# Will this change to a Trainium2 kernel pass its check?

The kernel runs 3 model parts in a row (pe, gru, lumina) on the 8 cores of one Trainium2 chip. It is written with Tile and Bass and kept as a source tree under src/, which a build step joins into one file. The check builds it, runs it in the instruction-level simulator with the race detector on, and compares the outputs with a reference. The source before the change passes.

## The change

~~~diff
--- a/src/pe/layer.py
+++ b/src/pe/layer.py
@@ -55,6 +55,7 @@
     attention.run(k, projected, s, after_maxes)
     read = mod.keep(k, k.mod)
     k.pe.after(k.dve, read)
+    k.x.departed(k.sp, k.x.sent)
     for key, out, in_ in down[4:]:
         k.stream.push(key, out, in_, [(k.pe, k.mod)])
     h2 = output.run(k, own[0].mark, lambda count: warm(k, banks.of("warm_wo"), count))
~~~

## Review

The change adds one line to src/pe/layer.py, a call of k.x.departed with k.sp and k.x.sent between the after call and the pushes of down. What surrounds that line, and what runs before and after it in the layer?

~~~text
$ cat -n src/pe/layer.py | sed -n '1,80p'
1	from src.common import banks, consts, tables, vectors
2	from src.common.lines import Batch
3	from src.common.warm import warm
4	from src.gru import layer as gru_layer
5	from src.lumina import layer as lumina_layer
6	from src.lumina import load as lumina_load
7	from src.lumina import mod
8	from src.pe import attention, first, load, mlp, output, project
9	from src.pe.config import TILES
10	class Loads:
11	    def __init__(self, k):
12	        tc = k.tc
13	        self.early, self.late, self.consts, self.qkv = (Batch(tc, n) for n in ("early", "late", "consts", "qkv"))
14	        self.angles, self.own = Batch(tc, "angles"), Batch(tc, "own")
15	        self.x = [Batch(tc, f"x{t}") for t in range(TILES)]
16	def start(k):
17	    loads = Loads(k)
18	    load.x_and_weights(k, loads.x, loads.qkv)
19	    consts.load(k, loads.consts)
20	    tables.use(k, tables.GATES)
21	    vectors.load_early(k, loads.early)
22	    load.angles(k, loads.angles)
23	    vectors.load_late(k, loads.late)
24	    return loads
25	def run(k):
26	    nc, sb = k.nc, k.sb
27	    loads = start(k)
28	    loads.x[TILES - 1].done(k.sp)
29	    up, down = load.up_weights(k), load.down_weights(k)
30	    for key, out, in_ in (*load.output_weights(k), *up[:6]):
31	        k.stream.push(key, out, in_)
32	    projected, s = first.run(k, loads)
33	    k.pe.after(k.act, projected.tables)
34	    k.cols = vectors.turn(k, loads.late, project.BANK_SPARE)
35	    silu = mod.condition(k, (k.pool, k.cols))
36	    own = []
37	    def load_behind_projections():
38	        k.sp.after(k.pe, projected.last)
39	        k.sp.after(k.pe, projected.turns[2, 0].turned)
40	        k.sp.after(k.dve, projected.turns[2, 0].raw)
41	        k.pool.after(k.dve, projected.turns[2, 0].raw)
42	        k.sp.after(k.pool, k.pool.mark(nc.gpsimd.memset(sb.pe_xo[:, 1], 0.0)))
43	        load.own_rows(k, loads.own)
44	        for key, out, in_ in (*lumina_load.mod_weights(k), *up[6:], *down[:4]):
45	            k.stream.push(key, out, in_)
46	    projected.late[1] = load_behind_projections
47	    def after_maxes():
48	        own.append(output.Own(k, loads.own, s.max_ring.read[s.max_ring.count - 1]))
49	        def column(j):
50	            k.mod = mod.columns(k, silu, (j,))
51	        calls = [lambda j=j: column(j) for j in range(9)]
52	        for i, call in enumerate(own[0].calls()):
53	            calls.insert(2 * i, call)
54	        return calls
55	    attention.run(k, projected, s, after_maxes)
56	    read = mod.keep(k, k.mod)
57	    k.pe.after(k.dve, read)
58	    for key, out, in_ in down[4:]:
59	        k.stream.push(key, out, in_, [(k.pe, k.mod)])
60	    h2 = output.run(k, own[0].mark, lambda count: warm(k, banks.of("warm_wo"), count))
61	    tables.use(k, tables.GELU)
62	    mod.send(k, read, h2)
63	    act, x2_mark = mlp.up(k, h2)
64	    tables.use(k, tables.GATES)
65	    for line in (k.act, k.dve):
66	        k.x.departed(line, k.x.sent)
67	    gru_layer.prefetch(k, lumina_load.projection_weights(k))
68	    lumina_layer.prefetch_early(k)
69	    k.gains = mod.gains(k)
70	    entry = gru_layer.Entry(k, gru_layer.small_loads(k, [(k.pe, k.wo_done)]))
71	    angles = lumina_layer.Angles(k)
72	    return mlp.down(k, act, x2_mark, entry.chunk), entry, angles
~~~

Where in src/ is departed defined and called, and where is the count sent written or read?

~~~text
$ grep -rnE 'departed|\bsent\b' src
src/pe/layer.py:66:        k.x.departed(line, k.x.sent)
src/schedule.py:62:        k.x.departed(k.pool, k.x.sent)
src/common/exchange.py:4:        self.left, self.sent = tc.alloc_semaphore("exchange_left"), 0
src/common/exchange.py:11:        self.sent += self.nc.gpsimd.remote_dma_broadcast_local_sem_inc
src/common/exchange.py:13:        return self.sent
src/common/exchange.py:23:    def departed(self, line, sent):
src/common/exchange.py:24:        if line.seen.get("left", 0) < sent:
src/common/exchange.py:25:            line.e.wait_ge(self.left, sent)
src/common/exchange.py:26:            line.seen["left"] = sent
src/lumina/reduce.py:9:    k.x.departed(line, k.send_free)
src/lumina/mlp.py:30:    k.send_free = k.x.sent
~~~

The departed method is in src/common/exchange.py lines 23 to 26, and sent grows on line 11; layer.py calls it for k.act and k.dve on line 66, after mlp.up. What does the whole exchange class do, and how does it count a send and its arrival?

~~~text
$ cat -n src/common/exchange.py | sed -n '1,60p'
1	class Exchange:
2	    def __init__(self, tc, nc):
3	        self.tc, self.nc = tc, nc
4	        self.left, self.sent = tc.alloc_semaphore("exchange_left"), 0
5	        self.came = {}
6	    def send(self, key, dst, src, behind=None, **pattern):
7	        if behind:
8	            self.arrived(*behind)
9	        sem = self.tc.alloc_semaphore(f"came_{key}")
10	        self.nc.gpsimd.remote_dma_broadcast_einops(dst, src, sem, self.left, **pattern)
11	        self.sent += self.nc.gpsimd.remote_dma_broadcast_local_sem_inc
12	        self.came[key] = (sem, 16)
13	        return self.sent
14	    def gather(self, key, dst, src, behind=None):
15	        return self.send(key, dst, src, behind, repeat="R p f -> S p R f")
16	    def scatter(self, key, dst, src, behind=None):
17	        return self.send(key, dst, src, behind, rearrange="R p S f -> S p R f")
18	    def arrived(self, line, key):
19	        sem, value = self.came[key]
20	        if line.seen.get(key, 0) < value:
21	            line.e.wait_ge(sem, value)
22	            line.seen[key] = value
23	    def departed(self, line, sent):
24	        if line.seen.get("left", 0) < sent:
25	            line.e.wait_ge(self.left, sent)
26	            line.seen["left"] = sent
~~~

The output stage runs after the added line and is given own[0].mark, and its sends, if any, may share the left semaphore. What does src/pe/output.py issue, on which engines, and does it send through k.x?

~~~text
$ cat -n src/pe/output.py | sed -n '1,80p'
1	from src.common import banks, consts, norm, vectors
2	from src.common.names import ALU, P
3	from src.pe.config import EPS, KC, OWN, WIDTH
4	BANKS, BANK_B, BANKS_OWN, BANKS_NORM, BANKS_NORM_B = (banks.of(name) for name in ("wo", "wo_b", "own", "norm", "norm_b"))
5	A, B = slice(0, P), slice(P, OWN)
6	class Own:
7	    def __init__(self, k, batch, free):
8	        self.k = k
9	        batch.done(k.pe)
10	        k.pe.after(*free)
11	    def calls(self):
12	        return [lambda i=i: self.quarter(i) for i in range(4)]
13	    def quarter(self, i):
14	        k, nc, sb, half = self.k, self.k.nc, self.k.sb, i // 2
15	        ps = sb.bank_bf(BANKS_OWN[half])[:, 0 : 4 * OWN].rearrange("p (k t) -> p k t", k=4)
16	        for c in (2 * i, 2 * i + 1):
17	            nc.tensor.transpose(ps[:, c % 4, 0:P], sb.pe_xo[:, 0, c * P : (c + 1) * P], sb.k_ident[:, :])
18	            inst = nc.tensor.transpose(ps[:, c % 4, P:OWN], sb.pe_xo[:, 1, c * P : (c + 1) * P], sb.k_ident[:, 0:32])
19	        if i % 2:
20	            k.dve.after(k.pe, k.pe.mark(inst))
21	            k.dve.after(k.pool, k.cols)
22	            rows = slice(4 * half, 4 * half + 4)
23	            bias = sb.v_bols[:, rows].unsqueeze(2).broadcast_to([P, 4, OWN])
24	            self.mark = k.dve.mark(nc.vector.tensor_tensor(out=sb.pe_x2e[:, rows], in0=ps, in1=bias, op=ALU.add))
25	def first_tokens(k, x_mark):
26	    nc, sb = k.nc, k.sb
27	    for j in range(2):
28	        k.x.arrived(k.pe, f"mix{j}")
29	    for i in range(2):
30	        k.stream.wait(k.pe, f"w_o{i}")
31	    k.pe.after(k.dve, x_mark)
32	    k.dve.after(k.dve, x_mark)
33	    read, parts = {}, []
34	    for m in range(KC):
35	        ps = sb.bank(BANKS[m % 4])[:, 0:P]
36	        k.pe.after(k.dve, read.get(m - 4))
37	        for r in range(KC):
38	            inst = nc.tensor.matmul(ps, lhsT=sb.w_o[:, r, m * P : (m + 1) * P], rhs=sb.pe_mixall[:, r, A], start=(r == 0), stop=(r == KC - 1))
39	        k.dve.after(k.pe, k.pe.mark(inst))
40	        x = sb.pe_x2e[:, m, A]
41	        read[m] = k.dve.mark(nc.vector.scalar_tensor_tensor(out=x, in0=ps, scalar=vectors.col(k, "pe_ls_a", m), in1=x, op0=ALU.mult, op1=ALU.add))
42	        k.act.after(k.dve, read[m])
43	        parts.append((sb.pe_x2b[:, m, A], k.act, k.act.mark(nc.scalar.copy(sb.pe_x2b[:, m, A], x))))
44	    return read[KC - 1], parts
45	def last_tokens(k):
46	    nc, sb = k.nc, k.sb
47	    k.x.arrived(k.pe, "mix2")
48	    n = OWN - P
49	    ps = sb.bank(BANK_B)[:, 0 : KC * n].rearrange("p (m t) -> p m t", t=n)
50	    for m in range(KC):
51	        for r in range(KC):
52	            w = sb.w_o[:, r, m * P : (m + 1) * P]
53	            inst = nc.tensor.matmul(ps[:, m], lhsT=w, rhs=sb.pe_mixall[:, r, B], start=m + r == 0, stop=r == KC - 1, skip_group_check=True)
54	    k.wo_done = k.pe.mark(inst)
55	    k.dve.after(k.pe, k.wo_done)
56	    x, t, scale = sb.pe_x2e[:, :, B], sb.pe_cb[:, :, :], vectors.col(k, "pe_ls_a", 0, KC).unsqueeze(2).broadcast_to([P, KC, n])
57	    k.dve.chain(nc.vector.tensor_mul(t, ps, scale))
58	    mark = k.dve.mark(nc.vector.tensor_add(x, t, x))
59	    k.act.after(k.dve, mark)
60	    return mark, (k.act, k.act.mark(nc.scalar.copy(sb.pe_x2b[:, :, B], x)))
61	def run(k, x_mark, warm):
62	    sb, eps = k.sb, consts.eps(k, EPS)
63	    mark, parts = first_tokens(k, x_mark)
64	    (last_mark, rounded), ready = last_tokens(k), []
65	    first = norm.feature_norm(
66	        k, sb.pe_x2e[:, :, A], mark, parts, sb.pe_c[:, :, :], sb.pe_sq[:, :, A], sb.pe_rstd[:, 1, A], sb.pe_rstd[:, 0, A], KC, P, WIDTH,
67	        eps, BANKS_NORM, sb.pe_h2[:, :, A], lambda i: vectors.col(k, "pe_g_m", i), lambda i: vectors.col(k, "pe_b_m", i),
68	    )
69	    next(first)
70	    last = norm.short_norm(
71	        k, last_mark, sb.pe_x2e[:, :, B], sb.pe_x2b[:, :, B], rounded, sb.pe_cb[:, :, :], sb.pe_sq[:, :, B], sb.pe_rstd[:, 1, B], sb.pe_rstd[:, 0, B], KC, OWN - P,
72	        WIDTH, eps, BANKS_NORM_B, sb.pe_h2[:, :, B], vectors.col(k, "pe_g_m", 0, KC), vectors.col(k, "pe_b_m", 0, KC), lambda i, m: ready.append((k.dve, m)),
73	    )
74	    next(last)
75	    next(first)
76	    warm(3)
77	    next(last)
78	    warm(5)
79	    marks = norm.finish(first)
80	    norm.finish(last)
~~~

Line 11 of src/common/exchange.py grows sent, and which sends come before line 58 of layer.py is not yet shown. Where in src/ are the methods of k.x used, and where is the object made?

~~~text
$ grep -rnE '\bk\.x\b|Exchange|exchange\.' src
src/main.py:4:from src.common.exchange import Exchange
src/main.py:18:        self.stream, self.x = Stream(tc, self.sp), Exchange(tc, nc)
src/pe/output.py:28:        k.x.arrived(k.pe, f"mix{j}")
src/pe/output.py:47:    k.x.arrived(k.pe, "mix2")
src/pe/layer.py:66:        k.x.departed(line, k.x.sent)
src/pe/attention.py:79:        k.x.scatter(f"mix{j}", sb.pe_mixall[:, :, own : own + each], sb.pe_mix[:, :, own : own + each])
src/schedule.py:38:        k.x.arrived(k.pool, "nall")
src/schedule.py:49:        k.x.arrived(k.pool, "att1")
src/schedule.py:55:        k.x.arrived(k.sp, "h2b")
src/schedule.py:62:        k.x.departed(k.pool, k.x.sent)
src/common/results.py:11:        k.x.send(key, self.buf[:, at : at + n], src, repeat="R p f -> S R p f")
src/common/results.py:15:            k.x.arrived(line, key)
src/common/exchange.py:1:class Exchange:
src/lumina/reduce.py:9:    k.x.departed(line, k.send_free)
src/lumina/reduce.py:17:    k.x.scatter(f"{key}{half}", dst, k.sb.l_send[:, :, chunks].rearrange("p s m t -> p s (m t)"), (k.pool, behind))
src/lumina/reduce.py:21:    k.x.arrived(k.pe, f"{key}{half}")
src/lumina/output.py:37:        k.x.gather(f"h2{'ab'[half]}", sb.l_h2all[:, :, chunks].rearrange("p r c t -> p r (c t)"), sb.l_h2[:, chunks].rearrange("p c t -> p (c t)"), (k.pool, "att1"))
src/lumina/mlp.py:16:            k.x.arrived(k.pe, ("h2a", "h2b")[c // 6])
src/lumina/mlp.py:30:    k.send_free = k.x.sent
src/lumina/project.py:57:    k.x.arrived(k.pe, "nall")
src/lumina/mod.py:35:    k.x.gather("mod", k.sb.l_mod[:, :, :], k.sb.l_modown[:, :])
src/lumina/mod.py:38:    k.x.arrived(k.dve, "mod")
src/lumina/enter.py:29:    k.x.gather("nall", sb.l_nall[:, :, :, :].rearrange("p r c t -> p r (c t)"), sb.l_nT[:, :, :].rearrange("p c t -> p (c t)"), (k.pool, "mod"))
~~~

The k.x uses show three sends, mix0 to mix2, in src/pe/attention.py line 79, and the gather of mod in src/lumina/mod.py line 35 follows without a behind. Three hazards arise: the left count at the new wait could be met by the mod increment, k.sp could block loads that a scatter needs, and the down loads could be late or overlap. What orders the mod gather?

~~~text
$ cat -n src/lumina/mod.py | sed -n '1,60p'
1	from src.common import banks, vectors
2	from src.common.names import ACT, P
3	from src.lumina.config import GAIN_A, GAIN_M, KC, SHIFT_A
4	BANK = banks.of("mod")
5	def vector(k, which, c=0, count=1):
6	    at = KC * which + c
7	    return k.sb.l_mod[:, :, :].rearrange("p r j -> p (r j)")[:, at : at + count]
8	def condition(k, cols):
9	    nc, sb = k.nc, k.sb
10	    cond = vectors.col(k, "lumina_cond", 0, KC)
11	    k.act.after(*cols)
12	    k.pool.after(*cols)
13	    k.pool.after(k.act, k.act.mark(nc.scalar.activation(out=sb.l_th[:, :], in_=cond, func=ACT.Tanh, scale=0.5)))
14	    k.pool.chain(nc.gpsimd.tensor_mul(sb.l_c0[:, :], sb.l_th[:, :], cond))
15	    k.pool.chain(nc.gpsimd.tensor_add(sb.l_c0[:, :], sb.l_c0[:, :], cond))
16	    return k.pool.mark(nc.gpsimd.tensor_scalar_mul(sb.l_silu[:, :], sb.l_c0[:, :], 0.5))
17	def chunk(k, j, silu):
18	    nc, sb = k.nc, k.sb
19	    k.pe.after(k.pool, silu)
20	    for i in range(3):
21	        k.stream.wait(k.pe, f"l_mod{i}")
22	    for c in range(KC):
23	        inst = nc.tensor.matmul(sb.bank(BANK)[:, j : j + 1], lhsT=sb.l_w_mod[:, c, j * P : (j + 1) * P], rhs=sb.l_silu[:, c : c + 1], start=(c == 0), stop=(c == KC - 1))
24	    return inst
25	def columns(k, silu, blocks):
26	    for j in blocks:
27	        inst = chunk(k, j, silu)
28	    return k.pe.mark(inst)
29	def keep(k, mark):
30	    k.dve.after(k.pe, mark)
31	    return k.dve.mark(k.nc.vector.tensor_add(k.sb.l_modown[:, :], k.sb.bank(BANK)[:, 0:9], vectors.col(k, "lumina_b_mod", 0, 9)))
32	def send(k, read, past):
33	    for line, m in (*past, (k.dve, read)):
34	        k.pool.after(line, m)
35	    k.x.gather("mod", k.sb.l_mod[:, :, :], k.sb.l_modown[:, :])
36	def gains(k):
37	    nc, sb = k.nc, k.sb
38	    k.x.arrived(k.dve, "mod")
39	    nc.vector.tensor_copy(sb.l_sh[:, :], vector(k, SHIFT_A, 0, KC))
40	    nc.vector.tensor_scalar_add(sb.l_g1[:, :], vector(k, GAIN_A, 0, KC), 1.0)
41	    return k.dve.mark(nc.vector.tensor_scalar_add(sb.l_g2[:, :], vector(k, GAIN_M, 0, KC), 1.0))
~~~

Line 11 of exchange.py adds to sent at each send, so at the added line sent holds the sends made inside attention.run. How does src/pe/attention.py make its scatters, and what orders them on their engine?

~~~text
$ cat -n src/pe/attention.py | sed -n '1,80p'
1	from src.common import banks, softmax, tables
2	from src.common.names import AXIS, P
3	from src.pe.config import CHUNKS, SCALE, TILES
4	PIECES = ((0, 512), (512, 768))
5	BANKS_MAX, BANKS_SCORE, BANKS_OUT, BANKS_EARLY = banks.of("max")[::2], banks.of("score"), banks.of("out"), banks.of("tile")
6	JOBS = [(j, h) for j in range(len(CHUNKS)) for h in range(2)]
7	SPARE = 9
8	EARLY = 2
9	LATER = (1, 3)
10	class State:
11	    def __init__(self, k):
12	        self.max_ring, self.score_ring = softmax.Pass(BANKS_MAX), softmax.Pass(BANKS_SCORE)
13	        self.early_ring = softmax.Pass(BANKS_EARLY)
14	        self.rows, self.scored, self.weighed, self.inverse, self.divided = {}, {}, {}, {}, {}
15	        self.first, self.maxes, row = [], [], None
16	        for i, job in enumerate(JOBS):
17	            first, second, finish = max_units(k, self, job, self.early_ring if i < EARLY else self.max_ring)
18	            self.first += first if i < EARLY else []
19	            units = second if i < EARLY else first + second
20	            self.maxes += [units[0], *([row] if row else []), *units[1:]]
21	            row = finish
22	        self.maxes.append(row)
23	    def early(self, k, count):
24	        for _ in range(count):
25	            self.first.pop(0)()
26	def max_units(k, s, job, ring):
27	    sb, nc = k.sb, k.nc
28	    j, h = job
29	    _, _, t0, n, _, _ = CHUNKS[j]
30	    tiles = n // P
31	    m, marks = sb.pe_m1[:, h, 0:tiles], []
32	    def unit(t, i):
33	        k0, width = PIECES[i]
34	        softmax.max_unit(k, (ring, s.max_ring)[i], sb.pe_qa[:, h, t0 + t * P : t0 + (t + 1) * P], sb.pe_ka[:, h], k0, width, sb.pe_m2[:, h, t, i : i + 1])
35	        if (t, i) == (tiles - 1, 1):
36	            k.dve.after(*s.max_ring.read[s.max_ring.count - 1])
37	            marks.append(k.dve.mark(nc.vector.reduce_max(out=m, in_=sb.pe_m2[:, h, 0:tiles], axis=AXIS.X)))
38	    def finish():
39	        s.rows[job] = softmax.max_rows(k, m, marks[0], tiles, s.max_ring, sb.pe_qa[64:65, h, t0 : t0 + n], k.dve)
40	    return [lambda t=t: unit(t, 0) for t in range(tiles)], [lambda t=t: unit(t, 1) for t in range(tiles)], finish
41	def units_of(job):
42	    tiles = 512 // CHUNKS[job[0]][3]
43	    return [(job, t, tiles) for t in range(0, TILES, tiles)]
44	def score(k, s, job, t, tiles):
45	    sb, (j, h) = k.sb, job
46	    _, _, t0, n, _, _ = CHUNKS[j]
47	    probs = (sb.pe_PT0, sb.pe_PT1)[h]
48	    if t == 0:
49	        k.pe.after(k.dve, s.rows[job])
50	    free = (k.pe, s.weighed.get((j - 1, h, t + tiles - 1)))
51	    keys = [sb.pe_ka[:, h, u * P : (u + 1) * P] for u in range(t, t + tiles)]
52	    s.scored[job, t] = softmax.score_unit(k, s.score_ring, sb.pe_qa[:, h, t0 : t0 + n], keys, n, SCALE, probs[:, t : t + tiles, 0:n], free)
53	def value(k, s, job, t, tiles):
54	    sb, (j, h) = k.sb, job
55	    n = CHUNKS[j][3]
56	    probs = (sb.pe_PT0, sb.pe_PT1)[h]
57	    if t == 0:
58	        k.pe.after(k.dve, s.divided.get((j - 1, h)))
59	    for u in range(t, t + tiles):
60	        s.weighed[j, h, u] = softmax.value_unit(k, sb.bank(BANKS_OUT[h])[:, 0:n], sb.pe_va[:, u, h * P : h * P + P], probs[:, u, 0:n], s.scored[job, t], u == 0, u == TILES - 1)
61	def invert(k, s, job):
62	    sb, (j, h) = k.sb, job
63	    n = CHUNKS[j][3]
64	    mine, sums = softmax.halves(h == 1)
65	    k.act.after(k.pe, s.weighed[j, h, TILES - 1])
66	    k.act.after(k.dve, s.divided.get((j - 1, h)))
67	    k.act.chain(softmax.log(k, sb.pe_ln[mine, 0:n], sb.bank(BANKS_OUT[h])[sums, 0:n]))
68	    s.inverse[job] = k.act.mark(softmax.inverse(k, sb.pe_rl[mine, 0:n], sb.pe_ln[mine, 0:n]))
69	def divide(k, s, job):
70	    sb, (j, h) = k.sb, job
71	    _, _, _, n, each, own = CHUNKS[j]
72	    mine = softmax.halves(h == 1)[0]
73	    src = sb.bank(BANKS_OUT[h])[mine, 0:n].rearrange("p (c w) -> p c w", w=each)
74	    rec = sb.pe_rl[mine, 0:n].rearrange("p (c w) -> p c w", w=each)
75	    k.dve.after(k.act, s.inverse[job])
76	    s.divided[job] = k.dve.mark(k.nc.vector.tensor_mul(sb.pe_mix[mine, :, own : own + each], src, rec))
77	    if h == 1:
78	        k.pool.after(k.dve, s.divided[job])
79	        k.x.scatter(f"mix{j}", sb.pe_mixall[:, :, own : own + each], sb.pe_mix[:, :, own : own + each])
80	def begin(k, p, n):
~~~

The wait on left is met by local increments of remote_dma_broadcast, whose count per send is remote_dma_broadcast_local_sem_inc. Where in lib/concourse is that name and the broadcast defined or simulated?

~~~text
$ grep -rnE 'local_sem_inc|def remote_dma_broadcast|remote_dma_broadcast_einops' lib/concourse
(library or docs, not printed)
~~~

mod.send waits on its past marks and on the vector mark of mod.keep, then gathers with no behind. The past argument is h2, which output.run returns. Lines 1 to 80 of src/pe/output.py end at norm.finish(last). What does run return, and so which engine marks stand before the mod gather?

~~~text
$ cat -n src/pe/output.py | sed -n '76,95p'
76	    warm(3)
77	    next(last)
78	    warm(5)
79	    marks = norm.finish(first)
80	    norm.finish(last)
81	    return [marks[0], marks[1], ready[-1]]
~~~

The pushes of down[4:] stand behind the new wait. What does mlp.up in src/pe/mlp.py wait for, and could a pe instruction ahead of the mod gather need a load that stands behind the new wait?

~~~text
$ cat -n src/pe/mlp.py | sed -n '1,70p'
1	from src.common import banks, vectors
2	from src.common.names import ACT, ALU, P
3	from src.pe.config import HIDDEN, KC, OWN
4	from src.pe.plan import DN_HEAD
5	HC = HIDDEN // P
6	BANKS, BANKS_DOWN, BANKS_ROWS = banks.of("up"), banks.of("down"), banks.of("rows0")
7	def up(k, ready):
8	    nc, sb = k.nc, k.sb
9	    act = {}
10	    for line, mark in ready:
11	        k.pe.after(line, mark)
12	    for j in range(HC):
13	        ps = sb.bank(BANKS[j % 8])[:, 0:OWN]
14	        if j % 4 == 0:
15	            k.stream.wait(k.pe, f"w_up{j // 4}")
16	        k.pe.after(k.act, act.get(j - 8))
17	        for c in range(KC):
18	            inst = nc.tensor.matmul(ps, lhsT=sb.w_up[:, j // 4, c, (j % 4) * P : (j % 4 + 1) * P], rhs=sb.pe_h2[:, c], start=(c == 0), stop=(c == KC - 1))
19	        k.act.after(k.pe, k.pe.mark(inst))
20	        act[j] = k.act.mark(nc.scalar.activation(out=sb.pe_hid[:, j], in_=ps, func=ACT.Gelu_apprx_tanh, bias=vectors.col(k, "pe_b_up", j), scale=1.0))
21	        if j % 4 == 3:
22	            k.up_done[j // 4] = k.pe.n
23	    bias = sb.v_bdls[:, :].unsqueeze(2).broadcast_to([P, KC, OWN])
24	    k.dve.after(*ready[-1])
25	    k.x2_moved = k.dve.mark(nc.vector.tensor_tensor(out=sb.pe_x2[:, :, :], in0=sb.pe_x2e[:, :, :], in1=bias, op=ALU.add))
26	    return act, k.x2_moved
27	def down(k, act, x2_mark, follow):
28	    nc, sb = k.nc, k.sb
29	    y = {}
30	    for m in range(KC):
31	        ps = sb.bank(BANKS_DOWN[m % 4])[:, 0:OWN]
32	        k.pe.after(k.act, act[24 + m % 4])
33	        k.pe.after(k.dve, y.get(m - 4))
34	        for j in range(HC):
35	            if m == 0:
36	                k.pe.after(k.act, act[j])
37	                if j % 4 == 0:
38	                    k.stream.wait(k.pe, f"w_dn{j // 4}")
39	            w = sb.w_dn[:, j] if j < DN_HEAD else sb.w_dn_tail[:, j - DN_HEAD]
40	            inst = nc.tensor.matmul(ps, lhsT=w[:, m * P : (m + 1) * P], rhs=sb.pe_hid[:, j], start=(j == 0), stop=(j == HC - 1))
41	        k.dve.after(k.pe, k.pe.mark(inst))
42	        k.dve.after(k.dve, x2_mark)
43	        y[m] = k.dve.mark(
44	            nc.vector.scalar_tensor_tensor(out=sb.pe_y0[:, m], in0=ps, scalar=vectors.col(k, "pe_ls_m", m), in1=sb.pe_x2[:, m], op0=ALU.mult, op1=ALU.add)
45	        )
46	        follow(m, y[m])
47	    k.down_done = k.pe.n
48	    return y
49	class RowsOf:
50	    def __init__(self, k, y):
51	        self.k, self.y = k, y
52	        self.a, self.b = k.sb.bank_bf(BANKS_ROWS[0]), k.sb.bank_bf(BANKS_ROWS[1])[0:32]
53	    def turn(self, chunks):
54	        k, sb = self.k, self.k.sb
55	        for m in chunks:
56	            k.pe.after(k.dve, self.y[m])
57	            k.nc.tensor.transpose(self.a[:, m * P : (m + 1) * P], sb.pe_y0[:, m, 0:P], sb.k_ident[:, :])
58	            inst = k.nc.tensor.transpose(self.b[:, m * P : (m + 1) * P], sb.pe_y0[:, m, P:OWN], sb.k_ident[:, :])
59	        self.turned = k.pe.mark(inst)
60	    def copy(self):
61	        k, sb = self.k, self.k.sb
62	        k.act.after(k.pe, self.turned)
63	        wide = k.act.mark(k.nc.scalar.copy(sb.pe_y0n[:, 0], self.a))
64	        return wide, k.act.mark(k.nc.scalar.copy(sb.pe_y0n[0:32, 1], self.b))
~~~

No line of output.py waits on left, so the mod gather on pool is ordered by arrivals at this core, not by departures. In lib/concourse/tile.py, lines 632 to 677 treat local_sem slots and broadcast increments. What do they say about counting several sends on one slot and waiting for a part of them?

~~~text
$ cat -n lib/concourse/tile.py | sed -n '625,685p'
(library or docs, not printed)
~~~

The wait of line 66 and those of schedule.py line 62 and reduce.py line 9 are the other waits on left. What does src/schedule.py place around them, and does any line order pool after left before the mod gather?

~~~text
$ cat -n src/schedule.py | sed -n '1,75p'
1	from concourse import mybir
2	from src.common import banks, tables
3	from src.common.results import Rows
4	from src.common.sections import passage
5	from src.common.warm import warm
6	from src.gru import layer as gru
7	from src.gru.output import rows as rows_of
8	from src.lumina import enter, fold, plan, project
9	from src.lumina import layer as lumina
10	from src.lumina import mlp as mlp_of_lumina
11	from src.pe import layer as pe
12	from src.pe import mlp
13	def run(k):
14	    with k.tc.manual_schedule(engines={mybir.EngineType.SP}):
15	        stages(k)
16	def stages(k):
17	    sb = k.sb
18	    y0, y1 = Rows(k, "y0", 160, 1024), Rows(k, "y1", 96, 768)
19	    y2 = [Rows(k, f"y2{half}", 32, 768) for half in "ab"]
20	    with passage(k, "trunk", plan.trunk_use(sb.rows), (), (y0, y1)):
21	        y, entry, angles = pe.run(k)
22	        angles.spread(k)
23	        ones, folded, y0_rows = enter.blank(k), fold.Fold(k), mlp.RowsOf(k, y)
24	        g, late = gru.run(k, entry, lambda: lumina.prefetch_late(k), folded, angles.make)
25	        x, free = enter.norm_and_send(k, g, late, lambda: y0_rows.turn(range(4)))
26	        folded.scale()
27	        folded.weights()
28	        last = rows_of(k, sb.l_xT[:, :, :], (k.dve, x), banks.of("rows1_late"), sb.g_y1[:, 1], k.act)
29	        y0_rows.turn(range(4, 8))
30	        wide, narrow = y0_rows.copy()
31	        for line, mark in free:
32	            k.pe.after(line, mark)
33	        project.seed(k, folded, (0,))
34	        warm(k, banks.of("warm_in"), 4)
35	        k.pe.after(k.act, narrow)
36	        project.seed(k, folded, (1,))
37	        enter.blank_rows(k)
38	        k.x.arrived(k.pool, "nall")
39	        y0.send(k, 0, 128, sb.pe_y0n[:, 0], (k.act, wide))
40	        y0.send(k, 128, 32, sb.pe_y0n[0:32, 1], (k.act, narrow))
41	        y1.send(k, 64, 32, sb.g_y1[0:32, 1], (k.act, last))
42	        turns, v = project.run(k, folded, angles.mark, ones)
43	    early = gru.Early(k, g)
44	    with passage(k, "heads", plan.HEADS_USE):
45	        lumina.weigh_heads(k, turns, v, early)
46	    def send_early():
47	        mark = early.rows()
48	        warm(k, banks.of("warm_wo2"), 3)
49	        k.x.arrived(k.pool, "att1")
50	        y1.send(k, 0, 64, sb.g_y1[0:64, 0], mark)
51	    with passage(k, "middle", plan.MIDDLE_USE, (y0, y1)):
52	        x2 = lumina.middle(k, x, send_early)
53	        for out in (y0, y1):
54	            out.arrived(k, k.sp)
55	        k.x.arrived(k.sp, "h2b")
56	        warm(k, banks.of("warm_wo2"), 12)
57	        tables.use(k, tables.SILU)
58	    y0.store(k, k.outs[0], 10)
59	    y1.store(k, k.outs[1], 6)
60	    with passage(k, "tail", plan.TAIL_USE, y2[:1], y2[1:]):
61	        mlp_of_lumina.run(k, x2, lambda half, rows, ready: y2[half].send(k, 0, 32, rows, ready))
62	        k.x.departed(k.pool, k.x.sent)
63	        y2[0].arrived(k, k.sp)
64	    y2[0].store(k, k.outs[2], 2, slice(0, 768))
65	    with passage(k, "last", (), y2[1:]):
66	        y2[1].arrived(k, k.sp)
67	    y2[1].store(k, k.outs[2], 2, slice(768, 1536), (k.nc.sync, k.nc.scalar))
~~~

The lines of schedule.py show no pool wait on left before the mod gather; its wait on line 62 comes in the tail. For a slot of a collective's sems that a send names as local_sem=, tile.py (lines 632 to 654) asks for no further send on it once it has a wait_inc that Pool does not execute, since such a send, if it completes before an earlier one, would supply the missing count. Here left is a plain semaphore. Does the check report that for k.sp and left?

## Verdict

1. The change makes k.sp wait for left at k.x.sent before it pushes down[4:]. At that point attention.run has traced the mix scatters (attention.py 77 to 79), and mod.send (layer.py 62) is still to come.
2. Deadlock: the delayed down weights are awaited in mlp.down (mlp.py 38), after the scatters and the mod gather. The scatters wait on k.dve (attention.py 78), so no cycle was found.
3. Memory: each push keeps its wait on k.pe at k.mod (layer.py 59), so the loads only become later. The change moves no tile.
4. Count: each send increments the same left (exchange.py 10 to 11). The mod gather has no behind (mod.py 35). Pool waits for k.dve and for the h2 marks (mod.py 33 to 34, output.py 81); the h2 marks follow arrivals of mix0 to mix2 at this core (output.py 28, 47). These do not prove that this core's own scatters have finished at the others, and nothing read makes pool wait for k.sp or for left there.
5. Before, the first waits on left stood at layer.py 66 and counted mod too; the next gather, nall, is behind a DVE mark that comes after those waits (enter.py 28).
6. Now mod's increments can stand in for unfinished ones of a mix scatter at the k.sp wait, or land unordered with it. This weighs most and likely fires as a semaphore race.

Forecast: semaphore race.

## The check

~~~text
tile_stack_pe_gru_lumina.py: 47 modules, 2147 lines
E   concourse.bass_interp.WorkerRaceCondition: Worker process crashed during simulation: 1 (exit code 1), 2 (exit code 1), 3 (exit code 1), 4 (exit code 1), 5 (exit code 1), 6 (exit code 1), 7 (exit code 1), 8 (exit code 1)
E   Worker 1 raised bass_rust.SemaphoreRace: Pool (I-1892) increments semaphore 112 from 48 to 64 and is not ordered after SP (I-1608)'s wait for it >= 48, which can be met by Pool (I-1221) (incremented it to 16), Pool (I-1467) (incremented it to 32), Pool (I-1602) (incremented it to 48) and also by Pool (I-1467) (incremented it to 32), Pool (I-1602) (incremented it to 48) and this update: on hardware the wait may pass after either.
E   (The other workers' errors are in this exception's `raised`, and on stderr.)
1 failed
~~~

## Finding the cause

The check answered yes: Pool's increment of semaphore 112 from 48 to 64 is not ordered after SP's wait for 48. Which races do the other workers name in check.log, and do they name the same semaphore and counts?

~~~text
$ grep -rnE 'Race: |RaceCondition: ' check.log
30:bass_rust.SemaphoreRace: Pool (I-1892) increments semaphore 112 from 48 to 64 and is not ordered after SP (I-1608)'s wait for it >= 48, which can be met by Pool (I-1221) (incremented it to 16), Pool (I-1467) (incremented it to 32), Pool (I-1602) (incremented it to 48) and also by Pool (I-1467) (incremented it to 32)
44:bass_rust.SemaphoreRace: Pool (I-1892) increments semaphore 112 from 48 to 64 and is not ordered after SP (I-1608)'s wait for it >= 48, which can be met by Pool (I-1221) (incremented it to 16), Pool (I-1467) (incremented it to 32), Pool (I-1602) (incremented it to 48) and also by Pool (I-1467) (incremented it to 32)
58:bass_rust.SemaphoreRace: Pool (I-1892) increments semaphore 112 from 48 to 64 and is not ordered after SP (I-1608)'s wait for it >= 48, which can be met by Pool (I-1221) (incremented it to 16), Pool (I-1467) (incremented it to 32), Pool (I-1602) (incremented it to 48) and also by Pool (I-1467) (incremented it to 32)
72:bass_rust.SemaphoreRace: Pool (I-1892) increments semaphore 112 from 48 to 64 and is not ordered after SP (I-1608)'s wait for it >= 48, which can be met by Pool (I-1221) (incremented it to 16), Pool (I-1467) (incremented it to 32), Pool (I-1602) (incremented it to 48) and also by Pool (I-1467) (incremented it to 32)
86:bass_rust.SemaphoreRace: Pool (I-1892) increments semaphore 112 from 48 to 64 and is not ordered after SP (I-1608)'s wait for it >= 48, which can be met by Pool (I-1221) (incremented it to 16), Pool (I-1467) (incremented it to 32), Pool (I-1602) (incremented it to 48) and also by Pool (I-1467) (incremented it to 32)
100:bass_rust.SemaphoreRace: Pool (I-1892) increments semaphore 112 from 48 to 64 and is not ordered after SP (I-1608)'s wait for it >= 48, which can be met by Pool (I-1221) (incremented it to 16), Pool (I-1467) (incremented it to 32), Pool (I-1602) (incremented it to 48) and also by Pool (I-1467) (incremented it to 32
114:bass_rust.SemaphoreRace: Pool (I-1892) increments semaphore 112 from 48 to 64 and is not ordered after SP (I-1608)'s wait for it >= 48, which can be met by Pool (I-1221) (incremented it to 16), Pool (I-1467) (incremented it to 32), Pool (I-1602) (incremented it to 48) and also by Pool (I-1467) (incremented it to 32
128:bass_rust.SemaphoreRace: Pool (I-1892) increments semaphore 112 from 48 to 64 and is not ordered after SP (I-1608)'s wait for it >= 48, which can be met by Pool (I-1221) (incremented it to 16), Pool (I-1467) (incremented it to 32), Pool (I-1602) (incremented it to 48) and also by Pool (I-1467) (incremented it to 32
142:E   concourse.bass_interp.WorkerRaceCondition: Worker process crashed during simulation: 1 (exit code 1), 2 (exit code 1), 3 (exit code 1), 4 (exit code 1), 5 (exit code 1), 6 (exit code 1), 7 (exit code 1), 8 (exit code 1)
[cut]
~~~

Two cures are open: pool waits for left itself before the mod gather, or pool follows SP. Where in src/ does pool wait or send between output.run and mod.send, and where is mod.send called?

~~~text
$ grep -rnE 'mod\.send|pool\.after|gpsimd\.' src
src/pe/first.py:10:    k.pool.after(k.pool, k.pool.n)
src/pe/first.py:11:    return k.pool.chain(k.nc.gpsimd.memset(part, value))
src/pe/norm.py:19:    k.pool.after(k.dve, s.stats[t])
src/pe/norm.py:20:    k.pool.chain(nc.gpsimd.tensor_scalar_add(rs, sb.v_mv[:, slot, 1:2], EPS))
src/pe/layer.py:41:        k.pool.after(k.dve, projected.turns[2, 0].raw)
src/pe/layer.py:42:        k.sp.after(k.pool, k.pool.mark(nc.gpsimd.memset(sb.pe_xo[:, 1], 0.0)))
src/pe/layer.py:63:    mod.send(k, read, h2)
src/pe/attention.py:78:        k.pool.after(k.dve, s.divided[job])
src/gru/layer.py:13:        k.pool.after(line, mark)
src/gru/state.py:32:    return k.pool.chain(k.nc.gpsimd.memset(k.sb.g_hT[:, :, :, :], 0.0))
src/common/results.py:10:            k.pool.after(line, mark)
src/common/consts.py:26:    nc.gpsimd.memset(sb.k_neghalf[:, :], -0.5)
src/common/consts.py:27:    nc.gpsimd.memset(sb.k_32th[:, :], 1 / 32)
src/common/consts.py:29:        inst = nc.gpsimd.memset(sb.k_eps[:, i : i + 1], eps)
src/common/consts.py:35:    return k.nc.gpsimd.tensor_tensor(out=x, in0=x, in1=k.sb.k_neghalf[0:rows, :].broadcast_to([rows, n]), op=ALU.pow)
src/common/rope.py:7:        k.pool.after(k.pe, self.turned)
src/common/rope.py:12:            spread = k.pool.mark(nc.gpsimd.tensor_copy(self.wide[:, 4 * i : 4 * i + n, h], src))
src/common/vectors.py:55:    k.pool.after(k.act, k.act.mark(nc.scalar.copy(sb.v_cols[:, 0:n], ps)))
src/common/vectors.py:56:    nc.gpsimd.tensor_mul(sb.v_bols[:, :], col(k, "pe_b_o", 0, 8), col(k, "pe_ls_a", 0, 8))
src/common/vectors.py:57:    return k.pool.chain(nc.gpsimd.tensor_mul(sb.v_bdls[:, :], col(k, "pe_b_down", 0, 8), col(k, "pe_ls_m", 0, 8)))
src/common/exchange.py:10:        self.nc.gpsimd.remote_dma_broadcast_einops(dst, src, sem, self.left, **pattern)
src/common/exchange.py:11:        self.sent += self.nc.gpsimd.remote_dma_broadcast_local_sem_inc
src/lumina/reduce.py:15:        k.pool.after(line, mark)
src/lumina/output.py:36:        k.pool.after(k.dve, mark)
src/lumina/mod.py:12:    k.pool.after(*cols)
src/lumina/mod.py:13:    k.pool.after(k.act, k.act.mark(nc.scalar.activation(out=sb.l_th[:, :], in_=cond, func=ACT.Tanh, scale=0.5)))
src/lumina/mod.py:14:    k.pool.chain(nc.gpsimd.tensor_mul(sb.l_c0[:, :], sb.l_th[:, :], cond))
src/lumina/mod.py:15:    k.pool.chain(nc.gpsimd.tensor_add(sb.l_c0[:, :], sb.l_c0[:, :], cond))
src/lumina/mod.py:16:    return k.pool.mark(nc.gpsimd.tensor_scalar_mul(sb.l_silu[:, :], sb.l_c0[:, :], 0.5))
src/lumina/mod.py:34:        k.pool.after(line, m)
src/lumina/enter.py:28:    k.pool.after(k.dve, normed)
src/lumina/enter.py:38:    k.pool.after(k.pe, k.down_done)
src/lumina/enter.py:42:    k.pool.after(k.pool, k.pool.n)
src/lumina/enter.py:43:    k.pool.mark(k.nc.gpsimd.memset(k.sb.l_mix[64:128, 1], 0.0))
src/lumina/enter.py:46:    k.pool.after(k.pe, k.down_done)
src/lumina/enter.py:47:    k.pool.after(k.pool, k.pool.n)
src/lumina/enter.py:48:    nc.gpsimd.memset(sb.l_qa[64:128, :, :], 0.0)
src/lumina/enter.py:49:    k.pool.chain(nc.gpsimd.memset(sb.l_ka[64:128, :, :], 1.0))
src/lumina/enter.py:50:    k.pool.chain(nc.gpsimd.memset(sb.l_va[:, :, :, :], 1.0))
src/lumina/enter.py:51:    return k.pool.mark(nc.gpsimd.memset(sb.l_w_o[64:128, 1], 0.0))
~~~

The log names one race, on semaphore 112 at 48 to 64, in each worker listed; layer.py line 63 is where mod.send is called, and the pool waits and instructions listed have no wait on left ahead of it there. Does a pool wait for the three scatters, placed ahead of the mod gather, cure the race while the SP wait stays?

Semaphore 112 is likely exchange_left (exchange.py line 4). Each send adds 16, so the three mix scatters (attention.py line 79) bring it to 48, and the added line 58 of layer.py makes SP wait for 48. The fourth send, the mod gather (mod.py line 35), raises it from 48 to 64. Ahead of that gather mod.send makes Pool wait for the DVE mark of mod.keep and for the h2 marks, which follow arrivals at this core; neither shows the departure of its own scatters. Thus the gather's increment could stand in for the first scatter's, as the message says: 32, 48 and this update meet the wait as well. The cure is that pool itself waits for the three departures before it triggers the gather; then no earlier increment is missing when the fourth can land, and SP's wait stays as the change meant.

~~~diff
--- a/src/pe/layer.py
+++ b/src/pe/layer.py
@@ -60,6 +60,7 @@
         k.stream.push(key, out, in_, [(k.pe, k.mod)])
     h2 = output.run(k, own[0].mark, lambda count: warm(k, banks.of("warm_wo"), count))
     tables.use(k, tables.GELU)
+    k.x.departed(k.pool, k.x.sent)
     mod.send(k, read, h2)
     act, x2_mark = mlp.up(k, h2)
     tables.use(k, tables.GATES)
~~~

The check likely passes: pool knows that all three scatters have left before the mod gather can add its 16, so the SP wait for 48 can no longer be met by that update in place of an earlier one. No cycle is expected, as the scatters need nothing that follows this wait.

~~~text
tile_stack_pe_gru_lumina.py: 47 modules, 2148 lines
Relative error of output 0 in the simulator: 2.944e-03
Relative error of output 1 in the simulator: 4.073e-03
Relative error of output 2 in the simulator: 4.555e-03
1 passed
~~~

## Why

The added line 58 of src/pe/layer.py makes SP wait for 48 on the semaphore left of src/common/exchange.py, the sum of three mix scatters at 16 each. The gather in src/lumina/mod.py line 35 adds a fourth 16, and Pool issued it without a wait on left. The check reported a SemaphoreRace on semaphore 112, which by engines and counts matches left: the increments to 32 and 48 and the update to 64 could meet the wait without the first. With a Pool wait for the departures ahead of mod.send, and SP's wait kept, the check passed.

On left, SP's wait for 48 failed while Pool sent a fourth time without waiting for the first three departures, and held once Pool waited for them; the source before the change had neither wait there and passed.

Read before the verdict: src/pe/layer.py:1-80, src/common/exchange.py:1-60, src/pe/output.py:1-80, src/lumina/mod.py:1-60, src/pe/attention.py:1-80, src/pe/output.py:76-95, src/pe/mlp.py:1-70, lib/concourse/tile.py:625-685, src/schedule.py:1-75.
